# Will this change to a Trainium2 kernel pass its check?

The kernel runs 3 model parts in a row (cnx2, whispe, mpt1b) on the 8 cores of one Trainium2 chip. It is written with Tile and Bass and kept as a source tree under src/, which a build step joins into one file. The check builds it, runs it in the instruction-level simulator with the race detector on, and compares the outputs with a reference. The source before the change passes.

## The change

~~~diff
--- a/src/common/root.py
+++ b/src/common/root.py
@@ -24,8 +24,9 @@
                 cc.remote_dma(places[rank, h], src[starts[h]:starts[h] + 16 * tiles, :], remote_sem=sem, pid=to.peer_pid, routing_id=to.peer_routing_id, dma_engine_mask=few(to.peer_dma_mask, engines))
             if rank == 0:
                 cc.wait_inc(sem, 16 * engines, acquire=[buf[:, :]])
-    def store(self, name, out):
+    def store(self, name, out, after):
         first, tiles, _ = PARTS[name]
+        self.g.nc.sync.keepalive_nop([self.g.nc.sync.lower_ap(after[:])])
         for arm in self.g.tc.SwitchCoreId([mybir.EngineType.SP], n=128):
             if arm.logical % 8 == 0:
                 self.g.nc.sync.dma_start(out=out[first:first + 128 * tiles, :], in_=self.bufs[name][:, :])
--- a/src/schedule.py
+++ b/src/schedule.py
@@ -49,19 +49,18 @@
         fold(g, s)
         columns(g, s, t["rows2"], config2.N_COLS, b[0], t["cols2"])
     st.issue("load.residual", load1.residual(g), queue=g.nc.scalar)
-    st.issue("load.K0", g.K[:4] + load2.qkv_weights(g))
+    st.issue("load.K0", g.K[:4] + load2.qkv_weights(g), after=[t["h12"]])
     consts.selections(g.nc, t, L)
     qkv3.slope_bias(g)
     with L.section("cnx2.up") as s:
         mix3.clear_weights(g, s)
         grn.sizes(g, s, b[7], up(g, s))
     grn.send(g)
-    st.issue("load.wq", g.w3[:1] + g.K[4:7] + g.wo2)
+    st.issue("load.wq", g.w3[:1] + g.K[4:7])
     with L.section("cnx2.gap2") as s:
-        flip(g, s, 0)
-        flip(g, s, 1)
+        for c in range(3):
+            flip(g, s, c)
         columns(g, s, t["rows3"], 16, b[1], t["cols3"])
-        warm(g, s, 4, b[7], t["wdn1"])
     for c in range(3):
         with L.section(f"cnx2.down{c}") as s:
             ready = None
@@ -70,6 +69,7 @@
                 act_table(g, ACT.Exp)
             down1.down(g, s, c, ready)
         down1.send(g, c)
+    st.issue("load.K7", [g.K[7], (t["wo2a"], g.wo2[0][1][:2])], sent=[t["yp12"]])
     with L.section("cnx2.owned") as s:
         down1.down(g, s, 3, only=0)
         m = merge(g, s, False, b[6])
@@ -86,11 +86,10 @@
         g.ex.gather(t["yA"][:, h, :], t["y0"][64 * h:64 * h + 16, :], "R i c -> S (R i) c")
     with L.section("whispe.gap") as s:
         down1.down(g, s, 3, only=1, ring="down1 rest")
-        for c in range(2, 7):
+        for c in range(3, 8):
             flip(g, s, c)
         fold3(g, s, "q")
-    down1.send(g, 3)
-    st.issue("load.o2", g.mlp2, sent=[t["hs2b"]])
+    st.issue("load.o2", [(t["wo2a"], g.wo2[0][1][2:]), g.wo2[1]], sent=[t["hs2b"]])
     a = g.attention = Attention(g)
     with L.section("whispe.first") as s:
         m_q, m_k, m_v = qkv(g, s)
@@ -106,7 +105,7 @@
         a.keep(s, 0)
     a.send_first()
     g.root.collect("y0", t["y0"], 4)
-    st.issue("load.w3", g.w3[1:2] + g.K[7:] + g.V[:7] + g.w3[2:], after=[t["rmixA"]])
+    st.issue("load.w3", g.mlp2 + g.w3[1:2], after=[t["rmixA"]])
 def first_rows(g):
     t, b, st, L, a = g.t, g.banks, g.stream, g.lanes, g.attention
     with L.section("whispe.attend") as s:
@@ -172,17 +171,15 @@
     with L.section("whispe.normB") as s:
         m = oproj(g, s, False, b[4])
         m, _ = pair_norm(g, s, "_B", b[4][:], t["zB"], b[4], config2.EPS, [m], keep=t["x2B"])
-        merge(g, s, True, b[7])
         to_mlp = t["zB"], pair_blocks, (b[5], b[6]), [((t["hsBa"], t["hsBb"]), t["cols2"], config2.COL_GM, config2.COL_BM)], ([m], [m])
         to_channels(g, s, *to_mlp, chunks=(0,))
     with L.section("whispe.normB2") as s:
         to_channels(g, s, *to_mlp, chunks=(1,))
     for c in "ab":
         g.ex.gather(t["hm" + c][:], t["hsB" + c][:], "R p k c -> S p R k c")
-    with L.section("mpt1b.gap") as s:
-        act_table(g, ACT.Exp)
-        flip(g, s, 7, ring="late", dve_too=False)
-    st.issue("load.V", g.V[7:] + load3.out_weights(g), after=[t["hmb"]])
+    down1.send(g, 3)
+    act_table(g, ACT.Exp)
+    st.issue("load.V", g.w3[2:] + g.V + load3.out_weights(g), sent=[t["hsBb"]])
 def next_token(g):
     t, b, L = g.t, g.banks, g.lanes
     with L.section("mpt1b.queries") as s:
@@ -190,7 +187,6 @@
         m, _ = pair_norm(g, s, "_3", t["y1A"][:], t["z3"], t["y1A"], config3.EPS, [m])
         m = qkv3.channels(g, s, b[1:3], [m])
         qkv3.queries(g, s, b[0], m)
-    g.root.collect("y0B", t["y0B"], 4)
     with L.section("mpt1b.scores") as s:
         m_w = fold3(g, s, "v")
         m = scores(g, s, b[1], b[2])
@@ -204,11 +200,11 @@
         with L.section(f"whispe.down{c}") as s:
             mlp.down(g, s, c)
         mlp.send(g, c)
-    for n in ("y0", "y0B"):
-        g.root.store(n, g.outs[0])
     with L.section("mpt1b.mix") as s:
+        merge(g, s, True, b[7])
         mix3.mix(g, s, b[0], b[2], b[6], m)
     mix3.send(g)
+    g.root.collect("y0B", t["y0B"], 4)
 def end(g):
     t, b, L = g.t, g.banks, g.lanes
     with L.section("mpt1b.residual") as s:
@@ -220,6 +216,8 @@
     with L.section("mpt1b.project") as s:
         out3.project(g, s, b[0])
     out3.send(g)
+    for n in ("y0", "y0B"):
+        g.root.store(n, g.outs[0], t["y11"])
     for c in range(2):
         g.root.store_gathered(f"y1{c}", g.outs[1])
     with L.section("mpt1b.finish") as s:
~~~

## Review

The diff moves merge(g, s, True, b[7]) from whispe.normB to mpt1b.mix, moves down1.send(g, 3), splits the wo2 loads, and delays the collect of y0B and the stores. Starting from those hunks in src/schedule.py: what stands between the old and the new places of these statements, and which banks and tiles do the statements there use?

~~~text
$ cat -n src/schedule.py | sed -n '160,235p'
160	        a.keep(s, 5)
161	        a.value(s, 7)
162	        a.keep(s, 6)
163	        a.keep(s, 7)
164	    a.send()
165	def own_rows(g):
166	    t, b, st, L = g.t, g.banks, g.stream, g.lanes
167	    with L.section("whispe.owned") as s:
168	        warm(g, s, 6, b[4], t["wdn2"])
169	        fold3(g, s, "k")
170	        mlp_first.owned(g, s, b[0])
171	    mlp_first.send_owned(g)
172	    with L.section("whispe.normB") as s:
173	        m = oproj(g, s, False, b[4])
174	        m, _ = pair_norm(g, s, "_B", b[4][:], t["zB"], b[4], config2.EPS, [m], keep=t["x2B"])
175	        merge(g, s, True, b[7])
176	        to_mlp = t["zB"], pair_blocks, (b[5], b[6]), [((t["hsBa"], t["hsBb"]), t["cols2"], config2.COL_GM, config2.COL_BM)], ([m], [m])
177	        to_channels(g, s, *to_mlp, chunks=(0,))
178	    with L.section("whispe.normB2") as s:
179	        to_channels(g, s, *to_mlp, chunks=(1,))
180	    for c in "ab":
181	        g.ex.gather(t["hm" + c][:], t["hsB" + c][:], "R p k c -> S p R k c")
182	    with L.section("mpt1b.gap") as s:
183	        act_table(g, ACT.Exp)
184	        flip(g, s, 7, ring="late", dve_too=False)
185	    st.issue("load.V", g.V[7:] + load3.out_weights(g), after=[t["hmb"]])
186	def next_token(g):
187	    t, b, L = g.t, g.banks, g.lanes
188	    with L.section("mpt1b.queries") as s:
189	        m = mlp_first.total(g, s)
190	        m, _ = pair_norm(g, s, "_3", t["y1A"][:], t["z3"], t["y1A"], config3.EPS, [m])
191	        m = qkv3.channels(g, s, b[1:3], [m])
192	        qkv3.queries(g, s, b[0], m)
193	    g.root.collect("y0B", t["y0B"], 4)
194	    with L.section("mpt1b.scores") as s:
195	        m_w = fold3(g, s, "v")
196	        m = scores(g, s, b[1], b[2])
197	        m = *m, qkv3.values(g, s, b[3], m_w)
198	        act_table(g, ACT.Gelu_apprx_tanh)
199	        for n, bank in enumerate((b[4], b[5], b[7], b[1])):
200	            if n == 3:
201	                L.pe.wait(*m)
202	            mlp.up(g, s, n, bank)
203	    for c in range(3):
204	        with L.section(f"whispe.down{c}") as s:
205	            mlp.down(g, s, c)
206	        mlp.send(g, c)
207	    for n in ("y0", "y0B"):
208	        g.root.store(n, g.outs[0])
209	    with L.section("mpt1b.mix") as s:
210	        mix3.mix(g, s, b[0], b[2], b[6], m)
211	    mix3.send(g)
212	def end(g):
213	    t, b, L = g.t, g.banks, g.lanes
214	    with L.section("mpt1b.residual") as s:
215	        out3.residual(g, s, (b[1], b[3]))
216	    for c in range(2):
217	        with L.section(f"whispe.total{c}") as s:
218	            mlp.total(g, s, c, b[6])
219	        g.root.gather(f"y1{c}", t[f"y1{c}"])
220	    with L.section("mpt1b.project") as s:
221	        out3.project(g, s, b[0])
222	    out3.send(g)
223	    for c in range(2):
224	        g.root.store_gathered(f"y1{c}", g.outs[1])
225	    with L.section("mpt1b.finish") as s:
226	        out3.finish(g, s)
227	    out3.store(g)
~~~

In src/schedule.py line 175 merge(g, s, True, b[7]) ran before mlp.up took b[7] at lines 199 to 202; the change puts it after them, at line 209. Following merge, from the moved call: where are merge and the names yB, y0B, yp12, yp3, wo2a, y11 and hsBb defined, placed and used over src?

~~~text
$ grep -rnE 'def merge|"y0B|y0B"|"yB"|yp12|yp3|wo2a|y11\b|"hs2?[Bb]b?"|hmb|def (down|send|flip)\(' src
src/mpt1b/mix.py:38:def send(g):
src/mpt1b/cache.py:3:def flip(g, s, c, ring="flip", dve_too=True):
src/mpt1b/out.py:18:def send(g):
src/cnx2/down.py:3:def down(g, s, c, ready=None, only=None, ring="down1"):
src/cnx2/down.py:13:def send(g, c):
src/cnx2/norm.py:26:def send(g):
src/cnx2/grn.py:21:def send(g):
src/cnx2/merge.py:3:def merge(g, s, rest, bank):
src/cnx2/merge.py:15:        s.done(L.act.mark(nc.scalar.copy(t["y0B"][:], bank[:64, :])), bank, t["y0B"])
src/cnx2/plan.py:18:    "y0": ("s2", 0, [128, 512], BF), "y0B": ("s2", 1024, [64, 512], BF),
src/schedule.py:77:        to_whispe = t["z2"], pair_blocks, (b[7], b[0]), [((t["hs2a"], t["hs2b"]), t["cols2"], config2.COL_GA, config2.COL_BA)], ([m], [m])
src/schedule.py:93:    st.issue("load.o2", g.mlp2, sent=[t["hs2b"]])
src/schedule.py:176:        to_mlp = t["zB"], pair_blocks, (b[5], b[6]), [((t["hsBa"], t["hsBb"]), t["cols2"], config2.COL_GM, config2.COL_BM)], ([m], [m])
src/schedule.py:181:        g.ex.gather(t["hm" + c][:], t["hsB" + c][:], "R p k c -> S p R k c")
src/schedule.py:185:    st.issue("load.V", g.V[7:] + load3.out_weights(g), after=[t["hmb"]])
src/schedule.py:193:    g.root.collect("y0B", t["y0B"], 4)
src/schedule.py:207:    for n in ("y0", "y0B"):
src/common/root.py:4:PARTS = {"y0": (0, 4, (0, 64)), "y0B": (512, 2, (0, 32)), "y10": (0, 2, (0, 64)), "y11": (256, 2, (32, 96))}
src/common/root.py:5:PLAN = {"land_y10": ("kt", 0, [128, 2, 1024], BF), "land_y11": ("kt", 4096, [128, 2, 1024], BF)}
src/common/root.py:14:        self.bufs = {n: g.nc.dram_tensor(f"root_{n}", [128 * PARTS[n][1], 1024], BF) for n in ("y0", "y0B")}
src/whispe/mlp.py:9:    s.done(mm, t["wup2"], t["hma"], t["hmb"], bank)
src/whispe/mlp.py:15:def down(g, s, c, *after):
src/whispe/mlp.py:21:def send(g, c):
src/whispe/plan.py:5:    "wqkv2": ("wb", 0, [128, 3, 8, 128], BF), "wo2a": ("wb", 6144, [128, 4, 1024], BF), "wo2b": ("wb", 14336, [128, 4, 1024], BF),
src/whispe/plan.py:9:    "hma": ("h1", 0, [128, 8, 4, 64], BF), "hmb": ("h1", 4096, [128, 8, 4, 64], BF),
src/whispe/plan.py:15:    "hs2a": ("s2", 4096, [128, 4, 64], BF), "hs2b": ("s2", 4608, [128, 4, 64], BF),
src/whispe/plan.py:22:    "x2B": ("s2", 19072, [128, 512], F32), "hsBa": ("s2", 21120, [128, 4, 64], BF), "hsBb": ("s2", 21632, [128, 4, 64], BF),
src/whispe/plan.py:23:    "y10": ("s2", 22144, [128, 512], BF), "y11": ("s2", 2048, [128, 512], BF),
src/whispe/plan.py:27:ARRIVALS = ("h2a", "h2b", "hma", "hmb", "yA", "rmixA", "rmix", "rypAa", "rypAb", "rsA", "yr20", "yr21", "yr22")
src/whispe/mlp_first.py:17:def down(g, s, downs, *after):
src/whispe/mlp_first.py:29:def send(g):
src/whispe/attend.py:81:    def send(self):
src/whispe/load.py:18:    return [(t[n], by_columns(t[n], src[:, at:at + 4, :])) for n, at in (("wo2a", 0), ("wo2b", 4))]
src/whispe/oproj.py:13:    return add_terms(g, s, bank, (slice(0, 64), slice(64, 128)), terms, [mix, res] + [t[n] for n in ("wo2a", "wo2b", "ident", "pick", "brows")])
~~~

The grep placed y0B at s2 1024 (src/cnx2/plan.py line 18), y11 at s2 2048 (src/whispe/plan.py line 23) and merge in src/cnx2/merge.py; it showed no plan line naming yp12, and no hsBb reader besides schedule.py and the plan. From that plan hit: where do the tiles that merge reads lie, and which tiles share those regions?

~~~text
$ cat -n src/cnx2/plan.py | sed -n '1,40p'
1	from src.cnx2.config import CHUNKS, OWN, ROWS
2	from src.common.consts import BF, F32
3	PLAN = {
4	    "wup1a": ("wa", 0, [128, 4, 512], BF), "wup1b": ("wa", 4096, [128, 4, 512], BF), "wdn1": ("wa", 8192, [128, 4, 1024], BF),
5	    "xw": ("hd", 0, [124, 1024], BF), "hid1": ("hd", 2048, [128, 4, 768], BF),
6	    "diag": ("d", 0, [128, 56, 128], BF),
7	    **{f"{n}1{c}": (region, 2048 * tiles[0], [128, len(tiles), 1024], BF) for n, region in (("yp", "d"), ("yr", "yr")) for c, tiles in enumerate(CHUNKS)},
8	    **{f"h1{c}": ("h1", 4096 * c, [128, 8, 8, ROWS], BF) for c in range(OWN // ROWS)},
9	    "xT0": ("s1", 0, [128, 4, 102], BF), "xT1": ("s1", 832, [128, 4, 102], BF), "z1": ("s1", 1664, [96, 1024], BF),
10	    "hs1": ("s1", 3712, [128, OWN // ROWS, 8, ROWS], BF),
11	    "xr1": ("s1", 5248, [96, 1024], BF), "ls1": ("s1", 7296, [128, 1024], BF),
12	    "rows1": ("s1", 9344, [72, 128], BF), "move": ("s1", 9600, [128, 102], BF), "move32": ("s1", 11040, [128, 102], F32),
13	    "junk1": ("s1", 9856, [128, 256], BF),
14	    "st1": ("s1", 10624, [96, 2, 6], F32), "mv1": ("s1", 10688, [96, 2], F32), "rs1": ("s1", 10720, [96, 1], F32),
15	    "nm1": ("s1", 10752, [96, 1], F32), "sq1": ("s1", 12096, [128, 12], F32), "size1": ("s1", 10816, [128, 4], F32),
16	    "part1": ("s1", 10848, [128, 1], F32), "allp1": ("s1", 10880, [128, 1], F32), "mine1": ("s1", 9856 + 512, [1, 1], F32), "tot1": ("s1", 10912, [128, 4], F32),
17	    "inv1": ("s1", 10944, [128, 1], F32), "sc1": ("s1", 10976, [128, 4], F32), "gs1": ("s1", 11008, [128, 4], F32),
18	    "y0": ("s2", 0, [128, 512], BF), "y0B": ("s2", 1024, [64, 512], BF),
19	}
20	ARRIVALS = (*(f"h1{c}" for c in range(OWN // ROWS)), "allp1", "yr10", "yr11", "yr12", "yr13")
~~~

The first grep pointed to src/cnx2/merge.py line 3, to the send and down functions in src/cnx2/down.py, and to src/mpt1b/plan.py not at all. The question for the placement lines over src: which tiles does every plan file place in which region and at which offset?

~~~text
$ grep -rnE '"[a-zA-Z0-9_{}]+": ?\("|s\.done|keepalive|^STREAM|in range\(.*\("' src
src/mpt1b/mix.py:4:    s.done(g.lanes.pool.mark(g.nc.gpsimd.memset(g.t["pT3"][:], 0.0)), g.t["pT3"])
src/mpt1b/mix.py:16:    s.done(m, t["P3"], t["ident"], b_p)
src/mpt1b/mix.py:22:        s.done(m_p[h], pT, b_p)
src/mpt1b/mix.py:25:    s.done(m, t["ones"], t["D3"], b_d)
src/mpt1b/mix.py:33:    s.done(m, *caches, pT, b_m)
src/mpt1b/mix.py:37:    s.done(m, t["mix3"], t["vT3"], b_d, b_m)
src/mpt1b/plan.py:4:    **{f"K{c}": ("ks", 4096 * c, [128, PER, 2, 128], BF) for c in range(CHUNKS)},
src/mpt1b/plan.py:5:    **{f"V{c}": ("ks", 4096 * c, [128, PER, 2, 128], BF) for c in range(CHUNKS)},
src/mpt1b/plan.py:6:    **{f"KT{c}": ("kt", 4096 * c, [128, PER, 2, 2, 64], BF) for c in range(CHUNKS)},
src/mpt1b/plan.py:7:    "wq3": ("wa", 0, [128, 16, 256], BF), "wk3": ("wa", 8192, [128, 16, 256], BF), "wv3": ("d", 0, [128, 16, 256], BF),
src/mpt1b/plan.py:8:    "wo3": ("yr", 0, [128, 16, 2, 128], BF),
src/mpt1b/plan.py:9:    "rmix3": ("h1", 8192, [128, 8, 128], BF), "ry2": ("hd", 0, [128, 8, 128], BF),
src/mpt1b/plan.py:10:    "z3": ("s1", 0, [128, 512], BF),
src/mpt1b/plan.py:11:    "h3a": ("s1", 1024, [128, 4, 64], BF), "h3b": ("s1", 1536, [128, 4, 64], BF),
src/mpt1b/plan.py:12:    "qT3": ("s1", 3072, [128, 128], BF), "prod3": ("s1", 3328, [128, 128], F32), "vT3": ("s1", 3840, [128, 128], F32),
src/mpt1b/plan.py:13:    "S3": ("s1", 4352, [128, 128], F32), "T3": ("s1", 4864, [128, 129], F32), "P3": ("s1", 5408, [128, 128], BF),
src/mpt1b/plan.py:14:    "D3": ("s1", 5920, [128, 128], BF), "mix3": ("s1", 6176, [128, 128], BF), "pT3": ("s1", 11584, [128, 2, 64, 2], BF),
src/mpt1b/plan.py:15:    "o3": ("s1", 6432, [128, 128], BF), "y1r": ("s1", 6944, [128, 1024], BF), "y2": ("s1", 8992, [128, 1024], BF),
src/mpt1b/plan.py:16:    "rows3": ("const", 7424, [16, 128], BF), "mxT": ("s1", 11520, [128, 1], F32), "smT": ("s1", 11552, [128, 1], F32),
src/mpt1b/fold.py:12:    s.done(m, w, cols)
src/mpt1b/fold.py:14:        s.done(first, w, cols)
src/mpt1b/cache.py:15:        s.done(m, K, t["ident"], bank)
src/mpt1b/cache.py:19:        s.done(m, KT, bank)
src/mpt1b/scores.py:17:    s.done(m, S, b_s, t["bias3"])
src/mpt1b/scores.py:21:    s.done(m, *caches, t["qT3"], t["prod3"], t["ones32"], t["ident32"], S, b_s, b_t)
src/mpt1b/scores.py:23:    s.done(m, mx, b_t)
src/mpt1b/scores.py:25:    s.done(m, T, mx, sm, b_t)
src/mpt1b/scores.py:29:    s.done(m_w, P)
src/mpt1b/scores.py:30:    s.done(m_d, D, T, sm, t["ident"])
src/mpt1b/qkv.py:22:        s.done(marks[c], out, banks[c])
src/mpt1b/qkv.py:39:    s.done(m, t["qT3"], t["prod3"], bank)
src/mpt1b/qkv.py:47:    s.done(m, t["wv3"], t["h3a"], t["h3b"], bank)
src/mpt1b/qkv.py:50:    s.done(m, t["vT3"], bank)
src/mpt1b/out.py:6:        s.done(m, t["selrow"], t["y1A"], banks[h])
src/mpt1b/out.py:8:        s.done(L.act.mark(nc.scalar.copy(t["y1r"][:, 512 * h:512 * h + 512], banks[h][:])), t["y1r"], banks[h])
src/mpt1b/out.py:15:    s.done(m, t["rmix3"], t["wo3"], bank)
src/mpt1b/out.py:17:    s.done(L.dve.mark(nc.vector.tensor_copy(t["o3"][:], bank[:, :128])), t["o3"], bank)
src/mpt1b/out.py:25:    s.done(m, t["y2"], t["ry2"], t["y1r"])
src/cnx2/down.py:12:        s.done(m, hid, t["wdn1"])
src/cnx2/norm.py:18:    s.done(m_0, st, mv, rs, nm, z, b[1], b[2])
(130 lines in all)
~~~

src/cnx2/plan.py line 11 places xr1 at s1 5248 with [96, 1024] and ls1 at s1 7296; src/mpt1b/plan.py lines 13 to 15 place T3, P3, D3, mix3 and o3 near the same offsets of s1. Line 8 of the second plan places wo3 at yr 0, where line 7 of the first puts the yr1 chunks. Which tiles and rows does merge read, and what marks does it wait on?

~~~text
$ cat -n src/cnx2/merge.py | sed -n '1,30p'
1	from src.cnx2.config import CHUNKS
2	from src.common.partials import add_terms
3	def merge(g, s, rest, bank):
4	    t, L, nc = g.t, g.lanes, g.nc
5	    rows, at, chunks = (32, 64, (3,)) if rest else (64, 0, (0, 1, 2))
6	    x = t["xr1"]
7	    terms = [(lambda h: t["ident"][:96, at:at + rows], lambda h, cols: x[:, cols]), (lambda h: t["pick"][:, 0, :rows], lambda h, cols: t["brows"][:, cols])]
8	    for c in chunks:
9	        for n, tile in enumerate(CHUNKS[c]):
10	            terms.append((lambda h, k=tile: t["sel"][:, k, :rows], lambda h, cols, c=c, n=n: t[f"yr1{c}"][:, n, cols]))
11	    used = [x] + [t[n] for n in ("ident", "pick", "brows", "sel")] + [t[f"yr1{c}"] for c in chunks]
12	    m = add_terms(g, s, bank, [slice(rows * h, rows * h + rows) for h in range(2)], terms, used)
13	    if rest:
14	        L.act.wait(m)
15	        s.done(L.act.mark(nc.scalar.copy(t["y0B"][:], bank[:64, :])), bank, t["y0B"])
16	    return m
~~~

Lines 5 to 11 of src/cnx2/merge.py show that the late merge reads all 96 rows of xr1 (s1 5248 to 7296 by 2048 bytes) in the product with ident. Two more hazards: wo3 (yr 0) against yr13, and b[7] after mlp.up. From PLAN, t and section: which code places the planned tiles, and what ends or orders their lives?

~~~text
$ grep -rnE 'PLAN|^CHUNKS|def section|def done|def issue|class |REGIONS|add_dep|release|\.tile\(|def wait|def mark' src
src/mpt1b/config.py:4:CHUNKS = 8
src/mpt1b/plan.py:3:PLAN = {
src/main.py:27:        for plan in (consts.PLAN, plan1.PLAN, plan2.PLAN, plan3.PLAN, root.PLAN):
src/cnx2/config.py:7:CHUNKS = ((0, 1), (2,), (3,), (4, 5))
src/cnx2/plan.py:3:PLAN = {
src/common/arena.py:3:REGIONS, _at = {}, 0
src/common/arena.py:17:    REGIONS[_name] = (_at, _bytes)
src/common/arena.py:20:class Arena:
src/common/arena.py:30:        start, room = REGIONS[region]
src/common/stream.py:3:class Stream:
src/common/stream.py:12:    def issue(self, name, loads, after=(), sent=(), queue=None):
src/common/order.py:2:class Lane:
src/common/order.py:5:    def mark(self, inst):
src/common/order.py:9:    def wait(self, *marks):
src/common/order.py:16:class Ring:
src/common/order.py:26:class Section:
src/common/order.py:29:    def done(self, mark, *tensors):
src/common/order.py:37:class Lanes:
src/common/order.py:48:    def section(self, name):
src/common/root.py:5:PLAN = {"land_y10": ("kt", 0, [128, 2, 1024], BF), "land_y11": ("kt", 4096, [128, 2, 1024], BF)}
src/common/root.py:6:ARRIVALS = tuple(PLAN)
src/common/root.py:11:class Root:
src/common/consts.py:9:PLAN = {
src/common/exchange.py:2:class Exchange:
src/whispe/config.py:4:CHUNKS = ((0, 1), (2,), (3,))
src/whispe/plan.py:4:PLAN = {
src/whispe/attend.py:5:class Attention:
src/build.py:43:class Module:
src/build.py:112:            self.edit(n.lineno, line.index(n.name.encode(), line.index(b"class " if isinstance(n, ast.ClassDef) else b"def ", n.col_offset) + 4), n.name, self.prefix + n.name)
~~~

The grep named src/common/arena.py, src/common/order.py and src/common/stream.py, and src/cnx2/config.py line 7 makes chunk 3 the tiles 4 and 5, so yr13 starts at yr 8192 by 2048 times 4, where wo3 ends (16 times 2 times 128 times 2 bytes). From the arena: is a tile a plain address, or does another tile's placement wait for its end?

~~~text
$ cat -n src/common/arena.py | sed -n '1,60p'
1	from concourse import mybir
2	SIZE = 212480
3	REGIONS, _at = {}, 0
4	for _name, _bytes in (
5	    ("const", 8192),
6	    ("wa", 16384),
7	    ("wb", 38912),
8	    ("ks", 32768),
9	    ("kt", 32768),
10	    ("d", 14336),
11	    ("h1", 12288),
12	    ("hd", 8192),
13	    ("yr", 12288),
14	    ("s1", 12544),
15	    ("s2", 23808),
16	):
17	    REGIONS[_name] = (_at, _bytes)
18	    _at += _bytes
19	assert _at <= SIZE, _at
20	class Arena:
21	    def __init__(self, nc, stack):
22	        self.nc = nc
23	        stack.enter_context(nc.sbuf_tensor("arena", [128, SIZE], mybir.dt.uint8))
24	        self.base = nc.sbuf_base - SIZE
25	        self.banks = [stack.enter_context(nc.psum_tensor(f"bank{i}", [128, 512], mybir.dt.float32)) for i in range(8)]
26	    def place(self, name, region, at, shape, dtype):
27	        size = mybir.dt.size(dtype)
28	        for n in shape[1:]:
29	            size *= n
30	        start, room = REGIONS[region]
31	        assert at % 32 == 0 and at + size <= room, (name, at, size, room)
32	        return self.nc.alloc_sbuf_tensor_at(name, shape, dtype, offset=self.base + start + at)
33	    def place_all(self, plan):
34	        return {n: self.place(n, *where) for n, where in plan.items()}
~~~

The same grep named Lane, Section and Lanes in src/common/order.py, and two hazards stay open there: xr1 in s1 against T3 and P3, and b[7] after mlp.up. From the done call in src/cnx2/merge.py line 15: what do done, wait and section register?

~~~text
$ cat -n src/common/order.py | sed -n '1,70p'
1	from contextlib import contextmanager
2	class Lane:
3	    def __init__(self, tc, engine, name):
4	        self.engine, self.sem, self.n, self.base = engine, tc.alloc_semaphore(name), 0, 0
5	    def mark(self, inst):
6	        inst.then_inc(self.sem, 1)
7	        self.n += 1
8	        return self, self.n
9	    def wait(self, *marks):
10	        need = {}
11	        for lane, n in marks:
12	            need[lane] = max(n, need.get(lane, 0))
13	        for lane, n in need.items():
14	            if n > lane.base:
15	                self.engine.wait_ge(lane.sem, n - lane.base)
16	class Ring:
17	    def __init__(self, *slots):
18	        self.slots, self.credits, self.n = slots, [()] * len(slots), 0
19	    def take(self, lane):
20	        at = self.n % len(self.slots)
21	        self.n += 1
22	        lane.wait(*self.credits[at])
23	        return at, self.slots[at]
24	    def give(self, at, *marks):
25	        self.credits[at] = marks
26	class Section:
27	    def __init__(self, settled):
28	        self.table, self.tail, self.settled, self.read = {}, [], settled, {}
29	    def done(self, mark, *tensors):
30	        lane, n = mark
31	        self.read.update({id(t): t for t in tensors if id(t) in self.settled})
32	        tensors = [t for t in tensors if id(t) not in self.settled]
33	        if tensors:
34	            self.table.setdefault((lane.sem, n - lane.base), []).extend(t[:] for t in tensors)
35	    def last(self, lane, *tensors):
36	        self.tail.append((lane, tensors))
37	class Lanes:
38	    def __init__(self, tc):
39	        nc = tc.nc
40	        self.tc = tc
41	        self.pe, self.act, self.dve, self.pool = (
42	            Lane(tc, e, n) for e, n in ((nc.tensor, "pe"), (nc.scalar, "act"), (nc.vector, "dve"), (nc.gpsimd, "pool")))
43	        self.all = (self.pe, self.act, self.dve, self.pool)
44	        self.settled = set()
45	    def settle(self, *tensors):
46	        self.settled |= {id(t) for t in tensors}
47	    @contextmanager
48	    def section(self, name):
49	        s = Section(self.settled)
50	        with self.tc.tile_critical(name=name, done=s.table):
51	            yield s
52	            for lane, tensors in s.tail:
53	                s.done((lane, lane.n), *tensors)
54	            used = [lane for lane in self.all if lane.n > lane.base]
55	            for lane in used:
56	                s.table.setdefault((lane.sem, lane.n - lane.base), [])
57	            s.table.setdefault((used[0].sem, 1), []).extend(t[:] for t in s.read.values())
58	        for lane in self.all:
59	            lane.base = lane.n
~~~

Tiles are plain addresses placed over each other (src/common/arena.py lines 26 to 34), and src/common/order.py line 50 hands each section's done table to tile_critical; those lines do not show whether statement order becomes order on memory. The xr1 hazard now turns on scores, called at line 196 before the moved merge: does it write T3, P3 and D3 in that earlier section?

~~~text
$ cat -n src/mpt1b/scores.py | sed -n '1,40p'
1	from src.common import softmax
2	from src.common.consts import ALU
3	from src.mpt1b.config import PAST, PER, SCALE
4	def scores(g, s, b_s, b_t):
5	    t, L, nc = g.t, g.lanes, g.nc
6	    pe, act, dve, pool = L.all
7	    S, T, P, D, mx, sm = (t[n] for n in ("S3", "T3", "P3", "D3", "mxT", "smT"))
8	    caches = [t[f"KT{c}"] for c in range(8)]
9	    for h in range(2):
10	        for b in range(64):
11	            c = h * 64 + b
12	            m = nc.tensor.matmul(b_s[:, c:c + 1], caches[b // PER][:, b % PER, h, :, :].rearrange("p q s -> p (q s)"), t["qT3"][:, c:c + 1], start=True, stop=True)
13	    dve.wait(pe.mark(m))
14	    for h in range(2):
15	        c = slice(h * 64, h * 64 + 64)
16	        m = dve.mark(nc.vector.tensor_scalar(S[:, c], b_s[:, c], SCALE, t["bias3"][:, h:h + 1], ALU.mult, ALU.add))
17	    s.done(m, S, b_s, t["bias3"])
18	    nc.tensor.matmul(b_t[:, PAST:PAST + 1], t["prod3"][:], t["ones32"][:, 0:1], start=True, stop=True)
19	    pe.wait(m)
20	    m = pe.mark(nc.tensor.transpose(b_t[:, :PAST], S[:], t["ident32"][:]))
21	    s.done(m, *caches, t["qT3"], t["prod3"], t["ones32"], t["ident32"], S, b_s, b_t)
22	    m = softmax.largest(g, mx, b_t[:, :PAST + 1], m)
23	    s.done(m, mx, b_t)
24	    m = softmax.exponentials(g, T, b_t[:, :PAST + 1], mx, sm, m)
25	    s.done(m, T, mx, sm, b_t)
26	    softmax.inverse(g, sm, m)
27	    m_w = dve.mark(nc.vector.tensor_scalar_mul(P[:], T[:, :PAST], sm[:, 0:1]))
28	    m_d = dve.mark(nc.vector.tensor_scalar(D[:], t["ident"][:], T[:, PAST:PAST + 1], sm[:, 0:1], ALU.mult, ALU.mult))
29	    s.done(m_w, P)
30	    s.done(m_d, D, T, sm, t["ident"])
31	    return m_w, m_d
~~~

Line 175 of src/schedule.py fed y0B, and the diff puts scores between xr1's last write and its read, which the order in src/common/order.py does not refuse by itself. The question that decides the kind of failure: does the simulator in lib record which tensor last wrote or owns an SBUF byte, and what does it raise on a foreign read?

~~~text
$ grep -rnE 'another tensor|stale|uninit|unwritten|owner|overlap.*(critical|depend)|shadow' lib/concourse
(library or docs, not printed)
~~~

Lines 16, 24, 27 and 28 of src/mpt1b/scores.py write S, T, P and D in mpt1b.scores, before the moved merge. The lib grep's output was not printed; its hits include a shadow memory field in lib/concourse/tile_rust.pyi line 474. Does lib, or do its simulator stubs, name a tensor's overwritten bytes as an error?

~~~text
$ grep -rnE 'overwritten|clobber|other tensor|different tensor|last writ|never written|another (tile|tensor|alloc)|ShadowMemory' lib/concourse
(library or docs, not printed)
~~~

The overlap of xr1 with T3, P3 and D3 is fixed by the plans and the section order, but a stall in the loads could come first. From the issue calls that the diff changes, and class Stream at src/common/stream.py line 3: what do after and sent wait for, and can load.K7, load.o2 or load.V block the queue there?

~~~text
$ cat -n src/common/stream.py | sed -n '1,50p'
1	def by_columns(out, src):
2	    return [(out[:, k:k + 4, c:c + 256], src[:, k:k + 4, c:c + 256]) for k in range(0, out.shape[1], 4) for c in range(0, out.shape[2], 256)]
3	class Stream:
4	    DEPTH = 40
5	    def __init__(self, tc):
6	        self.tc, self.nc = tc, tc.nc
7	        self.ring = [tc.alloc_semaphore(f"load{i}") for i in range(self.DEPTH)]
8	        self.gate, self.next = tc.alloc_semaphore("gate"), 0
9	    def _slot(self):
10	        self.next += 1
11	        return self.ring[(self.next - 1) % self.DEPTH]
12	    def issue(self, name, loads, after=(), sent=(), queue=None):
13	        queue, table = queue or self.nc.sync, {}
14	        assert len(loads) <= self.DEPTH
15	        with self.tc.tile_critical(name=name, done=table):
16	            if after or sent:
17	                if after:
18	                    queue.keepalive_nop([queue.lower_ap(t[:]) for t in after])
19	                if sent:
20	                    queue.clobber_nop([queue.lower_ap(t[:]) for t in sent])
21	                queue.nop().then_inc(self.gate, 1)
22	                table[(self.gate, 1)] = [t[:] for t in (*after, *sent)]
23	            for tensor, parts in loads:
24	                slot = self._slot()
25	                for out, src in parts:
26	                    queue.dma_start(out=out, in_=src).then_inc(slot, 16)
27	                table[(slot, 16 * len(parts))] = [tensor[:]]
~~~

Lines 16 to 22 of src/common/stream.py make after and sent keepalive and clobber nops on the load queue ahead of its transfers; they show no cycle, but do not exclude one. The overwritten-tensor grep's output was not printed, so bad read against NaN or inf stays open. The check is to show: does the read of xr1 in mpt1b.mix fail, and in which form?

## Verdict

1. The diff moves merge(g, s, True, b[7]) from whispe.normB (src/schedule.py line 175) into mpt1b.mix, behind scores (line 196). It also moves down1.send(g, 3), loads, flips, collect and store.
2. Merge reads xr1 as the moving operand of ident, 96 rows (src/cnx2/merge.py lines 5 to 7). xr1 lies at s1 5248 to 7296 (src/cnx2/plan.py line 11).
3. T3 ends at 4864 + 129 * 4 = 5380; P3 covers 5408 to 5664, D3 5920 to 6176 (src/mpt1b/plan.py lines 13 and 14). src/mpt1b/scores.py lines 24, 27 and 28 write them. Before, merge preceded these writes; now it follows them. Placement is by address (src/common/arena.py lines 26 to 34), so no slot protects xr1. This likely fires.
4. yr13 is safe from wo3: it starts at yr 2048 * 4 = 8192, where wo3 ends (16 * 2 * 128 * 2). yp13 likewise starts at d 8192, where wv3 ends (16 * 256 * 2).
5. b[7] is shared with mlp.up (line 199), which now comes first; its reader was not opened, so this is open but likely ordered between sections.
6. Load gates (src/common/stream.py lines 16 to 22), the earlier K7 load, the later wo2a loads, and the new keepalive in store remain open; a deadlock there is weighed as less likely.
7. The foreign bytes in xr1 weigh most: likely a bad read, with NaN or inf next.

Forecast: bad read.

## The check

~~~text
tile_stack_cnx2_whispe_mpt1b.py: 40 modules, 1376 lines
E   concourse.bass_interp.WorkerFailure: Worker process crashed during simulation: 1 (exit code 1), 2 (exit code 1), 3 (exit code 1), 4 (exit code 1), 5 (exit code 1), 6 (exit code 1), 7 (exit code 1), 8 (exit code 1)
E   Worker 1 raised RuntimeError: Attempt to read data for sbuf tensor timed_kernel/xr1_134 (id: 47) accessed memory that's potentially conflicting with
E     - timed_kernel/T3_264 (debug: Some(OpDebugInfo(OpDebugInfoData { op_name: None, tensorizer_id: None, filename: Some("tile_stack_cnx2_whispe_mpt1b.py"), lineno: Some(35), bass_funcname: Some("common_arena__Arena.place"), kernel_name: Some("test_tile_stack_cnx2_whispe_mpt1b:timed_kernel"), 
E     - timed_kernel/P3_265 (debug: Some(OpDebugInfo(OpDebugInfoData { op_name: None, tensorizer_id: None, filename: Some("tile_stack_cnx2_whispe_mpt1b.py"), lineno: Some(35), bass_funcname: Some("common_arena__Arena.place"), kernel_name: Some("test_tile_stack_cnx2_whispe_mpt1b:timed_kernel"), 
E     - timed_kernel/D3_266 (debug: Some(OpDebugInfo(OpDebugInfoData { op_name: None, tensorizer_id: None, filename: Some("tile_stack_cnx2_whispe_mpt1b.py"), lineno: Some(35), bass_funcname: Some("common_arena__Arena.place"), kernel_name: Some("test_tile_stack_cnx2_whispe_mpt1b:timed_kernel"), 
E    [len(self.mem_ids) = 189]
E   caused by RuntimeError: in instruction I-2712: OpDebugInfo(OpDebugInfoData { op_name: None, tensorizer_id: None, filename: Some("tile_stack_cnx2_whispe_mpt1b.py"), lineno: Some(328), bass_funcname: Some("common_partials__add_terms"), kernel_name: Some("test_tile_stack_cnx2_whispe_mpt1b:timed_kernel"), 
E   (The other workers' errors are in this exception's `raised`, and on stderr.)
1 failed
~~~

## Finding the cause

The check failed as a bad read: the read of xr1 in add_terms conflicts with T3, P3 and D3, as src/mpt1b/plan.py lines 13 and 14 place them. Moving those three tiles off s1 5248 to 7296 would keep the late merge. From the src/whispe/plan.py hits: which whispe tiles lie in s1 or elsewhere, so that free bytes can be found?

~~~text
$ cat -n src/whispe/plan.py | sed -n '1,30p'
1	from src.common.consts import BF, F32
2	from src.common.norm import stats_plan
3	from src.whispe.config import CHUNKS
4	PLAN = {
5	    "wqkv2": ("wb", 0, [128, 3, 8, 128], BF), "wo2a": ("wb", 6144, [128, 4, 1024], BF), "wo2b": ("wb", 14336, [128, 4, 1024], BF),
6	    "wup2": ("wb", 22528, [128, 8, 512], BF), "wdn2": ("wb", 30720, [128, 4, 1024], BF),
7	    **{f"{n}2{c}": ("wb", at + 2048 * tiles[0], [128, len(tiles), 1024], BF) for n, at in (("yp", 6144), ("yr", 14336)) for c, tiles in enumerate(CHUNKS)},
8	    "h2a": ("h1", 0, [128, 8, 4, 64], BF), "h2b": ("h1", 4096, [128, 8, 4, 64], BF),
9	    "hma": ("h1", 0, [128, 8, 4, 64], BF), "hmb": ("h1", 4096, [128, 8, 4, 64], BF),
10	    "yA": ("h1", 8192, [128, 2, 512], BF), "rmixA": ("h1", 10240, [128, 8, 64], BF), "rmix": ("h1", 11264, [128, 8, 64], BF),
11	    "rypAa": ("hd", 4096, [128, 256], BF), "rypAb": ("hd", 4608, [128, 256], BF), "rsA": ("hd", 5120, [128, 512], BF),
12	    "hid2": ("d", 8192, [128, 4, 512], BF),
13	    "rows2": ("s1", 12288, [48, 128], BF),
14	    "z2": ("s2", 2048, [128, 512], BF), "zA": ("s2", 3072, [128, 512], BF), "zB": ("s2", 2048, [128, 512], BF),
15	    "hs2a": ("s2", 4096, [128, 4, 64], BF), "hs2b": ("s2", 4608, [128, 4, 64], BF),
16	    "qT": ("s2", 5120, [128, 512], BF), "kT": ("s2", 6144, [128, 512], BF), "v2": ("s2", 7168, [128, 4, 128], BF),
17	    **{f"Pw{i}": ("s2", at, [128, 512], BF) for i, at in enumerate((8192, 9216, 19072, 20096))},
18	    "PT0": ("s2", 10240, [128, 4, 128], BF), "PT1": ("s2", 11264, [128, 4, 128], BF),
19	    "mixA": ("s2", 12288, [128, 64], BF), "mixT": ("s2", 12416, [128, 8, 4, 16], BF), "x2A": ("s2", 13440, [128, 512], F32),
20	    "hAa": ("s2", 15488, [128, 4, 64], BF), "hAb": ("s2", 16000, [128, 4, 64], BF), "hidA": ("s2", 16512, [128, 4, 64], BF),
21	    "ypAa": ("s2", 17024, [128, 256], BF), "ypAb": ("s2", 17536, [128, 256], BF), "sA": ("s2", 3072, [16, 512], BF), "y1A": ("s2", 18048, [128, 512], BF),
22	    "x2B": ("s2", 19072, [128, 512], F32), "hsBa": ("s2", 21120, [128, 4, 64], BF), "hsBb": ("s2", 21632, [128, 4, 64], BF),
23	    "y10": ("s2", 22144, [128, 512], BF), "y11": ("s2", 2048, [128, 512], BF),
24	    **{n: (*where, F32) for n, where in stats_plan(("_2", "_A", "_3", "_B"), "s2", 23168).items()},
25	    **{f"{n}{2 * r + i}": (region, at + 64 * j + 32 * i, [128, 1], F32) for r, (region, at) in enumerate((("s2", 23680), ("s1", 12160))) for j, n in enumerate(("mx", "sm")) for i in range(2)},
26	}
27	ARRIVALS = ("h2a", "h2b", "hma", "hmb", "yA", "rmixA", "rmix", "rypAa", "rypAb", "rsA", "yr20", "yr21", "yr22")
~~~

The merge shares its section with mix3.mix, whose tile mix3 (s1 6176 to 6432, src/mpt1b/plan.py line 14) also lies in xr1. From src/mpt1b/mix.py lines 16 to 37: which engine writes mix3, on what wait, and is it behind the matmuls of merge?

~~~text
$ cat -n src/mpt1b/mix.py | sed -n '1,45p'
1	from src.common.consts import ALU, BF
2	from src.mpt1b.config import PER
3	def clear_weights(g, s):
4	    s.done(g.lanes.pool.mark(g.nc.gpsimd.memset(g.t["pT3"][:], 0.0)), g.t["pT3"])
5	def mix(g, s, b_p, b_d, b_m, after):
6	    t, L, nc = g.t, g.lanes, g.nc
7	    pe, act, dve, pool = L.all
8	    caches, pT = [t[f"V{c}"] for c in range(8)], t["pT3"]
9	    ps = b_p[:].bitcast(BF)
10	    pe.wait(after[0])
11	    for q in range(2):
12	        for h in range(2):
13	            hp = slice(64 * h, 64 * h + 64)
14	            m = nc.tensor.transpose(ps[hp, 64 * q:64 * q + 64], t["P3"][hp, 64 * q:64 * q + 64], t["ident"][hp, hp])
15	    m = pe.mark(m)
16	    s.done(m, t["P3"], t["ident"], b_p)
17	    m_p = []
18	    for h, (lane, copy) in enumerate(((dve, nc.vector.tensor_copy), (act, nc.scalar.copy))):
19	        hp = slice(64 * h, 64 * h + 64)
20	        lane.wait(m)
21	        m_p.append(lane.mark(copy(pT[hp, :, :, h], ps[hp, :128].rearrange("p (q b) -> p q b", q=2))))
22	        s.done(m_p[h], pT, b_p)
23	    pe.wait(after[1])
24	    m = pe.mark(nc.tensor.matmul(b_d[:, :128], t["ones"][:], t["D3"][:], start=True, stop=True))
25	    s.done(m, t["ones"], t["D3"], b_d)
26	    dve.wait(m, after[2])
27	    m_new = dve.mark(nc.vector.tensor_tensor(t["vT3"][:], t["vT3"][:], b_d[:, :128], ALU.mult))
28	    pe.wait(*m_p)
29	    for b in range(64):
30	        for q in range(2):
31	            m = nc.tensor.matmul(b_m[:, 2 * b:2 * b + 2], caches[b // PER][:, b % PER, q, :], pT[:, q, b, :], start=(q == 0), stop=(q == 1))
32	    m = pe.mark(m)
33	    s.done(m, *caches, pT, b_m)
34	    dve.wait(m, m_new)
35	    by_head = lambda a: a.rearrange("p (h b) -> p h b", h=2)
36	    m = dve.mark(nc.vector.tensor_tensor(by_head(t["mix3"][:]), by_head(t["vT3"][:]), b_m[:, :128].rearrange("p (b h) -> p h b", h=2), ALU.add))
37	    s.done(m, t["mix3"], t["vT3"], b_d, b_m)
38	def send(g):
39	    g.ex.gather(g.t["rmix3"][:], g.t["mix3"][:], "R p c -> S p R c")
~~~

The s1 tiles of all the plans must be known before three are moved. From the region name in src/common/arena.py line 14: which tiles does every plan line place in s1, and which lines use xr1, ls1, rows1 or junk1?

~~~text
$ grep -rnE '"s1", |"(xr1|ls1|rows1|junk1|move|move32|y1r|y2|T3|P3|D3)"' src
src/mpt1b/mix.py:14:            m = nc.tensor.transpose(ps[hp, 64 * q:64 * q + 64], t["P3"][hp, 64 * q:64 * q + 64], t["ident"][hp, hp])
src/mpt1b/mix.py:16:    s.done(m, t["P3"], t["ident"], b_p)
src/mpt1b/mix.py:24:    m = pe.mark(nc.tensor.matmul(b_d[:, :128], t["ones"][:], t["D3"][:], start=True, stop=True))
src/mpt1b/mix.py:25:    s.done(m, t["ones"], t["D3"], b_d)
src/mpt1b/plan.py:10:    "z3": ("s1", 0, [128, 512], BF),
src/mpt1b/plan.py:11:    "h3a": ("s1", 1024, [128, 4, 64], BF), "h3b": ("s1", 1536, [128, 4, 64], BF),
src/mpt1b/plan.py:12:    "qT3": ("s1", 3072, [128, 128], BF), "prod3": ("s1", 3328, [128, 128], F32), "vT3": ("s1", 3840, [128, 128], F32),
src/mpt1b/plan.py:13:    "S3": ("s1", 4352, [128, 128], F32), "T3": ("s1", 4864, [128, 129], F32), "P3": ("s1", 5408, [128, 128], BF),
src/mpt1b/plan.py:14:    "D3": ("s1", 5920, [128, 128], BF), "mix3": ("s1", 6176, [128, 128], BF), "pT3": ("s1", 11584, [128, 2, 64, 2], BF),
src/mpt1b/plan.py:15:    "o3": ("s1", 6432, [128, 128], BF), "y1r": ("s1", 6944, [128, 1024], BF), "y2": ("s1", 8992, [128, 1024], BF),
src/mpt1b/plan.py:16:    "rows3": ("const", 7424, [16, 128], BF), "mxT": ("s1", 11520, [128, 1], F32), "smT": ("s1", 11552, [128, 1], F32),
src/mpt1b/scores.py:7:    S, T, P, D, mx, sm = (t[n] for n in ("S3", "T3", "P3", "D3", "mxT", "smT"))
src/mpt1b/out.py:8:        s.done(L.act.mark(nc.scalar.copy(t["y1r"][:, 512 * h:512 * h + 512], banks[h][:])), t["y1r"], banks[h])
src/mpt1b/out.py:24:        m = L.dve.mark(nc.vector.tensor_tensor(t["y2"][:, cols], t["ry2"][:, 4 * h:4 * h + 4, :].rearrange("p r c -> p (r c)"), t["y1r"][:, cols], ALU.add))
src/mpt1b/out.py:25:    s.done(m, t["y2"], t["ry2"], t["y1r"])
src/mpt1b/out.py:28:        g.nc.scalar.dma_start(out=g.outs[2][:, 1024 * q:1024 * q + 1024], in_=g.t["y2"][64 * q:64 * q + 64, :])
src/cnx2/merge.py:6:    x = t["xr1"]
src/cnx2/plan.py:9:    "xT0": ("s1", 0, [128, 4, 102], BF), "xT1": ("s1", 832, [128, 4, 102], BF), "z1": ("s1", 1664, [96, 1024], BF),
src/cnx2/plan.py:10:    "hs1": ("s1", 3712, [128, OWN // ROWS, 8, ROWS], BF),
src/cnx2/plan.py:11:    "xr1": ("s1", 5248, [96, 1024], BF), "ls1": ("s1", 7296, [128, 1024], BF),
src/cnx2/plan.py:12:    "rows1": ("s1", 9344, [72, 128], BF), "move": ("s1", 9600, [128, 102], BF), "move32": ("s1", 11040, [128, 102], F32),
src/cnx2/plan.py:13:    "junk1": ("s1", 9856, [128, 256], BF),
src/cnx2/plan.py:14:    "st1": ("s1", 10624, [96, 2, 6], F32), "mv1": ("s1", 10688, [96, 2], F32), "rs1": ("s1", 10720, [96, 1], F32),
src/cnx2/plan.py:15:    "nm1": ("s1", 10752, [96, 1], F32), "sq1": ("s1", 12096, [128, 12], F32), "size1": ("s1", 10816, [128, 4], F32),
src/cnx2/plan.py:16:    "part1": ("s1", 10848, [128, 1], F32), "allp1": ("s1", 10880, [128, 1], F32), "mine1": ("s1", 9856 + 512, [1, 1], F32), "tot1": ("s1", 10912, [128, 4], F32),
src/cnx2/plan.py:17:    "inv1": ("s1", 10944, [128, 1], F32), "sc1": ("s1", 10976, [128, 4], F32), "gs1": ("s1", 11008, [128, 4], F32),
src/cnx2/conv.py:21:    m_cols = columns(g, s, t["rows1"], 72, b[7], t["cols1"])
src/cnx2/conv.py:26:    pe.wait(dve.mark(nc.vector.tensor_copy(t["move"][:, :], t["move32"][:, :])))
src/cnx2/conv.py:31:            m = nc.tensor.matmul(bank[:, k * WINDOW:(k + 1) * WINDOW], t["xw"][:, at:at + 128], t["move"][:124, :], start=True, stop=True)
src/cnx2/conv.py:45:    s.last(pe, t["diag"], t["xw"], t["move"], t["ident"], t["cols1"], b[0], b[6])
src/cnx2/conv.py:46:    s.last(dve, t["move32"], t["move"], t["diag"])
src/cnx2/fold.py:4:        nc.vector.tensor_mul(t["wdn1"][:, m, :], t["wdn1"][:, m, :], t["ls1"][:])
src/cnx2/fold.py:5:    m = L.dve.mark(nc.vector.tensor_mul(t["brows"][0:1, :], t["brows"][0:1, :], t["ls1"][0:1, :]))
src/cnx2/fold.py:6:    s.done(m, t["wdn1"], t["brows"], t["ls1"])
src/cnx2/up.py:21:            m_q = dve.mark(nc.vector.scalar_tensor_tensor(t["junk1"][:].rearrange("p (r i) -> p r i", i=ROWS), o, 1.0, o, ALU.mult, ALU.mult, accum_out=sq[:, c * 4 + m:c * 4 + m + 1]))
src/cnx2/up.py:24:    s.done(m_q, hid, sq, t["junk1"])
src/cnx2/load.py:4:    return [(t["move32"], [(t["move32"][:, :], g.moves[bass.ds(pid, 1), :, :].rearrange("a i j -> (a i) j"))]),
src/cnx2/load.py:8:    parts, at = [(t["rows1"][0:56, :], ins["cnx2_taps0"][:, :].rearrange("j (k c) -> (j k) c", c=128))], 56
src/cnx2/load.py:10:        parts.append((t["rows1"][at:at + 8, :], ins[name][:].rearrange("(k c) -> k c", c=128)))
src/cnx2/load.py:12:    return [(t["rows1"], parts)]
(45 lines in all)
~~~

In src/mpt1b/mix.py lines 34 to 36 DVE writes mix3 after a PE mark, so the write follows merge's matmuls. The s1 lines leave s1 8992 to 10048 under y2, written only in src/mpt1b/out.py line 24, and under early cnx2 tiles. From the diff's first hunk: what do the late collect and store in src/common/root.py take and wait for?

~~~text
$ cat -n src/common/root.py | sed -n '1,55p'
1	from concourse import mybir
2	from concourse.replica_groups import get_cc_xor_peer_info
3	from src.common.consts import BF
4	PARTS = {"y0": (0, 4, (0, 64)), "y0B": (512, 2, (0, 32)), "y10": (0, 2, (0, 64)), "y11": (256, 2, (32, 96))}
5	PLAN = {"land_y10": ("kt", 0, [128, 2, 1024], BF), "land_y11": ("kt", 4096, [128, 2, 1024], BF)}
6	ARRIVALS = tuple(PLAN)
7	def few(mask, n):
8	    bits = [1 << b for b in range(16) if mask >> b & 1][:n]
9	    assert len(bits) == n, (mask, n)
10	    return sum(bits)
11	class Root:
12	    def __init__(self, g):
13	        self.g = g
14	        self.bufs = {n: g.nc.dram_tensor(f"root_{n}", [128 * PARTS[n][1], 1024], BF) for n in ("y0", "y0B")}
15	    def arrivals(self):
16	        return [b[:, :] for b in self.bufs.values()]
17	    def collect(self, name, src, engines):
18	        cc, sem, buf, (_, tiles, starts) = self.g.ex.cc, self.g.ex.slot(), self.bufs[name], PARTS[name]
19	        places = buf[:, :].rearrange("(t r i) (h c) -> r h t i c", r=8, i=16, h=2)
20	        for arm in self.g.tc.SwitchCoreId([mybir.EngineType.Pool], n=128):
21	            rank = arm.logical % 8
22	            to = get_cc_xor_peer_info(arm.logical, rank, node_id_4=arm.node_id_4)
23	            for h in range(2):
24	                cc.remote_dma(places[rank, h], src[starts[h]:starts[h] + 16 * tiles, :], remote_sem=sem, pid=to.peer_pid, routing_id=to.peer_routing_id, dma_engine_mask=few(to.peer_dma_mask, engines))
25	            if rank == 0:
26	                cc.wait_inc(sem, 16 * engines, acquire=[buf[:, :]])
27	    def store(self, name, out, after):
28	        first, tiles, _ = PARTS[name]
29	        self.g.nc.sync.keepalive_nop([self.g.nc.sync.lower_ap(after[:])])
30	        for arm in self.g.tc.SwitchCoreId([mybir.EngineType.SP], n=128):
31	            if arm.logical % 8 == 0:
32	                self.g.nc.sync.dma_start(out=out[first:first + 128 * tiles, :], in_=self.bufs[name][:, :])
33	    def gather(self, name, src):
34	        land, (_, tiles, starts) = self.g.t[f"land_{name}"], PARTS[name]
35	        for h in range(2):
36	            self.g.ex.gather(land[:, :, 512 * h:512 * h + 512], src[starts[h]:starts[h] + 16 * tiles, :], "R (t i) c -> S (R i) t c", sizes={"t": tiles})
37	    def store_gathered(self, name, out):
38	        first, tiles, _ = PARTS[name]
39	        self.g.nc.sync.dma_start(out=out[first:first + 128 * tiles, :].rearrange("(t p) c -> p t c", p=128), in_=self.g.t[f"land_{name}"][:])
~~~

Before three tiles go to s1 8992 to 10048 under y2, the time of its writers must be known. From the y2 hits at src/mpt1b/out.py lines 24 to 28: in which section does DVE write y2, and is that before mpt1b.mix ends?

~~~text
$ cat -n src/mpt1b/out.py | sed -n '1,30p'
1	from src.common.consts import ALU
2	def residual(g, s, banks):
3	    t, L, nc = g.t, g.lanes, g.nc
4	    for h in range(2):
5	        m = L.pe.mark(nc.tensor.matmul(banks[h][:], t["selrow"][:, h, :], t["y1A"][:], start=True, stop=True))
6	        s.done(m, t["selrow"], t["y1A"], banks[h])
7	        L.act.wait(m)
8	        s.done(L.act.mark(nc.scalar.copy(t["y1r"][:, 512 * h:512 * h + 512], banks[h][:])), t["y1r"], banks[h])
9	def project(g, s, bank):
10	    t, L, nc = g.t, g.lanes, g.nc
11	    for k in range(16):
12	        for q in range(2):
13	            m = nc.tensor.matmul(bank[64 * q:64 * q + 64, :128], t["rmix3"][:, k // 2, (k % 2) * 64:(k % 2) * 64 + 64], t["wo3"][:, k, q, :], start=(k == 0), stop=(k == 15))
14	    m = L.pe.mark(m)
15	    s.done(m, t["rmix3"], t["wo3"], bank)
16	    L.dve.wait(m)
17	    s.done(L.dve.mark(nc.vector.tensor_copy(t["o3"][:], bank[:, :128])), t["o3"], bank)
18	def send(g):
19	    g.ex.gather(g.t["ry2"][:], g.t["o3"][:], "R p c -> S p R c")
20	def finish(g, s):
21	    t, L, nc = g.t, g.lanes, g.nc
22	    for h in range(2):
23	        cols = slice(512 * h, 512 * h + 512)
24	        m = L.dve.mark(nc.vector.tensor_tensor(t["y2"][:, cols], t["ry2"][:, 4 * h:4 * h + 4, :].rearrange("p r c -> p (r c)"), t["y1r"][:, cols], ALU.add))
25	    s.done(m, t["y2"], t["ry2"], t["y1r"])
26	def store(g):
27	    for q in range(2):
28	        g.nc.scalar.dma_start(out=g.outs[2][:, 1024 * q:1024 * q + 1024], in_=g.t["y2"][64 * q:64 * q + 64, :])
~~~

y0B's late collect takes a slot and, on rank 0, calls wait_inc with its buffer in acquire (src/common/root.py lines 18 to 26); y2 is written in out.finish, called after mpt1b.mix, so s1 8992 to 10048 is free there. Line 18 calls ex.slot, found in src/common/exchange.py: does changing the order of sends let two exchanges share a semaphore?

~~~text
$ cat -n src/common/exchange.py | sed -n '1,60p'
1	GROUPS = [list(range(8))]
2	class Exchange:
3	    def __init__(self, cc):
4	        self.cc, self.next = cc, 0
5	    def slot(self):
6	        self.next += 1
7	        return self.cc.sems[self.next - 1]
8	    def _send(self, dst, src, alone=False, **how):
9	        sem = self.slot()
10	        inc = self.cc.remote_dma_broadcast_einops(dst, src, remote_sem=sem, **how)
11	        self.cc.wait_inc(sem, inc, acquire=[dst], block_collective=alone)
12	    def gather(self, dst, src, pattern, sizes=None, alone=False):
13	        self._send(dst, src, alone, repeat=pattern, sizes=sizes)
14	    def scatter(self, dst, src, pattern, sizes=None, alone=False):
15	        self._send(dst, src, alone, rearrange=pattern, sizes=sizes)
~~~

src/common/exchange.py lines 5 to 7 give each exchange a fresh entry of cc.sems, so the new order of sends shares no semaphore there. Whether the load ring's reuse or another order still fails was not read. The patch moves T3, P3 and D3 to s1 8992 to 10048: does the check then pass, or name a further fault?

The message names xr1 read in add_terms at bytes last written through T3, P3 and D3. xr1 covers s1 5248 to 7296 (src/cnx2/plan.py line 11); T3 covers 4864 to 5380, P3 5408 to 5664 and D3 5920 to 6176 (src/mpt1b/plan.py lines 13 and 14). The moved line merge(g, s, True, b[7]) in src/schedule.py set it off: merge, which multiplies all of xr1 by ident (src/cnx2/merge.py lines 5 to 7), ran in whispe.normB and now runs in mpt1b.mix, after scores wrote T3, P3 and D3 (src/mpt1b/scores.py lines 24, 27 and 28). The bytes at s1 8992 to 10048 lie under y2, which finish writes after mpt1b.mix.

~~~diff
--- a/src/mpt1b/plan.py
+++ b/src/mpt1b/plan.py
@@ -10,8 +10,8 @@
     "z3": ("s1", 0, [128, 512], BF),
     "h3a": ("s1", 1024, [128, 4, 64], BF), "h3b": ("s1", 1536, [128, 4, 64], BF),
     "qT3": ("s1", 3072, [128, 128], BF), "prod3": ("s1", 3328, [128, 128], F32), "vT3": ("s1", 3840, [128, 128], F32),
-    "S3": ("s1", 4352, [128, 128], F32), "T3": ("s1", 4864, [128, 129], F32), "P3": ("s1", 5408, [128, 128], BF),
-    "D3": ("s1", 5920, [128, 128], BF), "mix3": ("s1", 6176, [128, 128], BF), "pT3": ("s1", 11584, [128, 2, 64, 2], BF),
+    "S3": ("s1", 4352, [128, 128], F32), "T3": ("s1", 8992, [128, 129], F32), "P3": ("s1", 9536, [128, 128], BF),
+    "D3": ("s1", 9792, [128, 128], BF), "mix3": ("s1", 6176, [128, 128], BF), "pT3": ("s1", 11584, [128, 2, 64, 2], BF),
     "o3": ("s1", 6432, [128, 128], BF), "y1r": ("s1", 6944, [128, 1024], BF), "y2": ("s1", 8992, [128, 1024], BF),
     "rows3": ("const", 7424, [16, 128], BF), "mxT": ("s1", 11520, [128, 1], F32), "smT": ("s1", 11552, [128, 1], F32),
 }
~~~

The read of xr1 should find its own bytes, since T3 ends at 9508, P3 at 9792 and D3 at 10048, all beyond 7296 and written before y2. The check likely passes; a remaining fault in the load queue order, which was not followed to its end, would be the likeliest surprise.

~~~text
tile_stack_cnx2_whispe_mpt1b.py: 40 modules, 1376 lines
Relative error of output 0 in the simulator: 2.859e-03
Relative error of output 1 in the simulator: 4.538e-03
Relative error of output 2 in the simulator: 5.964e-03
1 passed
~~~

## Why

In src/schedule.py the change moves merge(g, s, True, b[7]) from whispe.normB, ahead of scores, to mpt1b.mix, behind it. Merge multiplies all 96 rows of xr1, placed at s1 5248 to 7296 by src/cnx2/plan.py line 11. By then src/mpt1b/scores.py lines 24, 27 and 28 have written T3 (4864 to 5380), P3 (5408 to 5664) and D3 (5920 to 6176). The failed run names xr1 as the tensor read, those three as conflicting, and add_terms as the place. Moving only T3, P3 and D3 to s1 8992 to 10048, with merge still late, made the check pass, which isolates this overlap.

In these runs merge's read of xr1 failed after T3, P3 and D3 were written on its bytes, and held before those writes or with the three placed elsewhere.

Read before the verdict: src/schedule.py:160-235, src/cnx2/plan.py:1-40, src/cnx2/merge.py:1-30, src/common/arena.py:1-60, src/common/order.py:1-70, src/mpt1b/scores.py:1-40, src/common/stream.py:1-50.
